# Will this change to a Trainium2 kernel pass its check?

The kernel runs 3 model parts in a row (tinystar, lstm, stablelm) on the 8 cores of one Trainium2 chip. It is written with Tile and Bass and kept as a source tree under src/, which a build step joins into one file. The check builds it, runs it in the instruction-level simulator with the race detector on, and compares the outputs with a reference. The source before the change passes.

## The change

~~~diff
--- a/src/duet.py
+++ b/src/duet.py
@@ -65,27 +65,28 @@
             steps.run(lanes, arena, c, ls, n, self.exchange, self.turn(5), pieces, sends)
             if n == 3:
                 norm.power(lanes, c, sl, self.exchange.cc.last_trigger)
-        with Section(lanes, "last_rows") as s:
+        with Section(lanes, "queries") as s:
             s.act.mark(lanes.nc.scalar.activation(c.spark[:], c.minus_half[:], Act.Exp))
             s.done(s.act, c.spark, c.minus_half)
+            self.stream.pump(s, len(self.stream.loads) - self.stream.sent)
             heads.spread(s, self.arena, self.c, self.sl)
-            self.stream.pump(s, len(self.stream.loads) - self.stream.sent)
-            self.project(3)(s)
+        self.decode()
         outputs.rows(self.exchange, ls, 3)
         outputs.store_tokens()
         outputs.store_rows()
-        self.decode()
         for half in range(2):
             self.exchange.gather(sl.mixall[half][:].rearrange("p r u b -> p r (u b)"), sl.mixt[half][:].rearrange("p u b -> p (u b)"))
         for half in range(2):
             output.run(lanes, arena, c, sl, half)
-        self.exchange.gather(sl.y2all[:], sl.y2[:])
+            rows = slice(half * 64, half * 64 + 64)
+            self.exchange.gather(sl.y2all[rows], sl.y2[rows])
     def decode(self):
         with Section(self.lanes, "decode") as s:
             d = attend.Decode(s, self.arena, self.c, self.sl)
             d.prepare()
             for g in range(4):
                 d.scores(g)
+            self.project(3)(s)
             for g in range(4):
                 d.rows(g)
                 d.top(g)
--- a/src/schedule.py
+++ b/src/schedule.py
@@ -14,7 +14,7 @@
 from src.tinystar import layers as tinystar
 from src.tinystar import load as tinystar_load
 from src.tinystar.plan import Plan as TinystarPlan
-SENDS = 2 + STEPS + STEPS + 1 + 1 + STEPS // 2 + 2 + 1
+SENDS = 2 + STEPS + STEPS + 1 + 1 + STEPS // 2 + 2 + 2
 def all_loads(ins, c, ts, ls, sl):
     first, second = tinystar_load.loads(ins, ts, 0), tinystar_load.loads(ins, ts, 1)
     halves = stablelm_load.cache(sl.keys, ins["stablelm_k_past"], 2)
@@ -49,5 +49,7 @@
                 stablelm_load.columns(s, arena, c, sl, 4)
         tinystar.run(lanes, arena, c, ts, stream, exchange, ins, between, before_last, keys)
         Duet(lanes, arena, c, ls, sl, keys, stream, exchange).run(ts.x, outputs)
-    nc.sync.dma_start(out=outs[2][:, :], in_=sl.y2all[:].rearrange("b r n -> b (r n)"))
+    for half in range(2):
+        rows = slice(half * 64, half * 64 + 64)
+        nc.sync.dma_start(out=outs[2][rows, :], in_=sl.y2all[rows].rearrange("b r n -> b (r n)"))
 
--- a/src/stablelm/plan.py
+++ b/src/stablelm/plan.py
@@ -36,7 +36,9 @@
         self.turned = late.take("sl_turned", [P, GROUPS, P], F32)
         self.back = late.take("sl_back", [P, GROUPS, P], BF16)
         self.weights = late.take("sl_weights", [P, GROUPS, P], BF16)
-        self.px = [late.take(f"sl_px{g}", [P, 2, 8, PER], BF16) for g in range(GROUPS)]
+        self.px = [late.take(f"sl_px{g}", [P, 2, 8, PER], BF16) for g in range(GROUPS - 1)]
+        self.px.append(arena.region("act", skip=43904).take("sl_px3", [P, 2, 8, PER], BF16))
+        late.take("sl_gap", [P, 2, 8, PER], BF16)
         self.y2all = late.take("sl_y2all", [P, 8, OWN], BF16)
         self.ht = arena.region("act", skip=26112).take("sl_ht", [P, KT, P], BF16)
         late = arena.region("act", skip=26112)
~~~

## Review

The change moves projection 3 into the decode section, splits the last gather by half, and moves sl_px3 to region act at skip 43904. What does src/duet.py hold around the changed sections?

~~~text
$ cat -n src/duet.py | sed -n '1,80p'
1	from src.common import norm
2	from src.common.order import Section
3	from src.common.types import Act
4	from src.lstm import cell, project, start, steps
5	from src.stablelm import attend, heads, load, output
6	class Duet:
7	    def __init__(self, lanes, arena, c, ls, sl, keys, stream, exchange):
8	        self.lanes, self.arena, self.c, self.ls, self.sl, self.stream, self.exchange = lanes, arena, c, ls, sl, stream, exchange
9	        self.keys = keys
10	        self.own = [lanes.dma(f"own{i}") for i in range(5)]
11	    def turn(self, n):
12	        return lambda s: self.keys.turn(s, n)
13	    def pump(self, n):
14	        return lambda s: self.stream.pump(s, n)
15	    def drive(self, i, quarters, step=(0, 1)):
16	        return lambda s: cell.drive(s, self.arena, self.c, self.ls, i, quarters, step)
17	    def second_drive(self, s):
18	        s.pe.wait(s.dve, s.dve.n)
19	        self.drive(0, range(4), (1,))(s)
20	    def by_step(self, n):
21	        return lambda s: s.give(("inputs", n // 2), s.dve, cell.by_step(s, s.dve, self.ls, n // 2, n % 2))
22	    def own_inputs(self, i):
23	        def piece(s):
24	            s.sp.wait(s.dve, s.dve.n)
25	            project.own_columns(s, self.c, self.ls, i, self.own[i])
26	        return piece
27	    def project(self, i):
28	        return lambda s: project.pair(s, self.arena, self.c, self.ls, i, 7)
29	    def first_rows(self, s):
30	        project.first_rows(s, self.arena, self.c, self.ls, 6)
31	    def statistics(self, s):
32	        heads.statistics(s, self.sl)
33	        load.own_input(s, self.c, self.sl, self.own[4])
34	    def turned(self, s):
35	        heads.turned(s, self.arena, self.c, self.sl)
36	    def qkv(self, part):
37	        return lambda s: heads.project(s, self.arena, self.c, self.sl, part)
38	    def rotate(self, s):
39	        heads.rotate(s, self.sl)
40	    def pieces(self):
41	        low, high = (0, 1), (2, 3)
42	        return (
43	            (self.pump(2), self.second_drive, self.own_inputs(0), self.by_step(2), self.by_step(3), self.drive(1, low), self.turn(3)),
44	            (self.pump(2), self.own_inputs(1), self.drive(1, high), self.turn(6)),
45	            (self.pump(2), self.project(0), self.first_rows, self.by_step(4), self.by_step(5), self.drive(2, low)),
46	            (self.pump(2), self.own_inputs(2), self.drive(2, high), self.statistics, self.turn(5)),
47	            (self.pump(2), self.by_step(6), self.by_step(7), self.drive(3, low), self.turned),
48	            (self.pump(2), self.own_inputs(3), self.drive(3, high), self.qkv(0), self.turn(3)),
49	            (self.pump(2), self.project(1), self.qkv(1)),
50	            (self.pump(2), self.project(2), self.qkv(2), self.rotate),
51	        )
52	    def sends(self):
53	        ls, sl, gather = self.ls, self.sl, self.exchange.gather
54	        inputs = lambda n: lambda: start.send_inputs(ls, self.exchange, n)
55	        rows = lambda i: lambda: self.outputs.rows(self.exchange, ls, i)
56	        tokens = lambda: self.outputs.tokens(self.exchange, ls)
57	        return ((inputs(4),), (inputs(5),), (lambda: gather(sl.x[:], ls.first[:]), inputs(6)), (inputs(7),), (rows(0),), (), (rows(1),),
58	                (rows(2), tokens))
59	    def run(self, x, outputs):
60	        self.outputs = outputs
61	        lanes, arena, c, ls, sl = self.lanes, self.arena, self.c, self.ls, self.sl
62	        start.turned(lanes, arena, c, ls, x, self.exchange)
63	        start.start_state(lanes, arena, c, ls)
64	        for n, (pieces, sends) in enumerate(zip(self.pieces(), self.sends())):
65	            steps.run(lanes, arena, c, ls, n, self.exchange, self.turn(5), pieces, sends)
66	            if n == 3:
67	                norm.power(lanes, c, sl, self.exchange.cc.last_trigger)
68	        with Section(lanes, "last_rows") as s:
69	            s.act.mark(lanes.nc.scalar.activation(c.spark[:], c.minus_half[:], Act.Exp))
70	            s.done(s.act, c.spark, c.minus_half)
71	            heads.spread(s, self.arena, self.c, self.sl)
72	            self.stream.pump(s, len(self.stream.loads) - self.stream.sent)
73	            self.project(3)(s)
74	        outputs.rows(self.exchange, ls, 3)
75	        outputs.store_tokens()
76	        outputs.store_rows()
77	        self.decode()
78	        for half in range(2):
79	            self.exchange.gather(sl.mixall[half][:].rearrange("p r u b -> p r (u b)"), sl.mixt[half][:].rearrange("p u b -> p (u b)"))
80	        for half in range(2):
~~~

Lines 68 to 79 show project(3) before rows(3) and decode after the stores. The change puts project.pair(…, 3, 7) between d.scores and d.rows. What does src/stablelm/plan.py place in each region, and where does skip 43904 fall in region act?

~~~text
$ cat -n src/stablelm/plan.py | sed -n '1,75p'
1	from src.common.types import BF16, F32, P
2	from src.stablelm.config import BATCH, CHUNK, GROUPS, HALF, HEADS, KT, OWN, PER, ROT, RUN
3	KB = 1024
4	VALUES = (("ring", 18 * KB), ("ring", 27 * KB), ("ring", 36 * KB), ("ring", 45 * KB), ("raw", 0), ("ring", 0), ("ring", 54 * KB), ("raw", 8 * KB))
5	class Plan:
6	    def __init__(self, arena):
7	        const = arena.region("const", skip=14 * KB + 512)
8	        self.rows = const.take("sl_rows", [2 * KT, P], BF16)
9	        self.vec = const.take("sl_vec", [P, 2 * KT], F32)
10	        self.bias = const.take("sl_bias", [1, 3 * OWN], BF16)
11	        self.cs16 = const.take("sl_cs16", [P, 4, ROT], BF16)
12	        self.cs = const.take("sl_cs", [P, 4, ROT], F32)
13	        self.stack = const.take("sl_stack", [P, OWN // HEADS], BF16)
14	        self.place = const.take("sl_place", [P, PER], F32)
15	        self.quarter = const.take("sl_quarter", [P, GROUPS], F32)
16	        self.w = [arena.region("ring", skip=skip * KB).take(f"sl_w{n}", [P, KT, OWN], BF16) for n, skip in (("q", 0), ("k", 9), ("v", 54))]
17	        self.w_o = arena.region("ring", skip=9 * KB).take("sl_w_o", [P, KT, OWN], BF16)
18	        keys = arena.region("keys")
19	        self.keys = [keys.take(f"sl_k{i}", [P, CHUNK, RUN], BF16) for i in range(BATCH // CHUNK)]
20	        self.values = [arena.region(name, skip=skip).take(f"sl_v{i}", [P, CHUNK, RUN], BF16) for i, (name, skip) in enumerate(VALUES)]
21	        early = arena.region("act")
22	        self.x = early.take("sl_x", [P, 8, P], BF16)
23	        self.xown = early.take("sl_xown", [P, OWN], BF16)
24	        self.st = early.take("sl_st", [P, 2, 6], F32)
25	        self.mv = early.take("sl_mv", [P, 2], F32)
26	        self.rstd = early.take("sl_rstd", [P, 1], F32)
27	        self.stat = early.take("sl_stat", [P, 8, GROUPS], F32)
28	        early = arena.region("act", skip=3 * KB)
29	        self.qkv = early.take("sl_qkv", [P, 3 * OWN], F32)
30	        self.rot = early.take("sl_rot", [P, 2, 8 * 2 * ROT], F32)
31	        self.qd = early.take("sl_qd", [P, HEADS, P], BF16)
32	        self.qx = early.take("sl_qx", [P, 8, BATCH], BF16)
33	        self.xn = arena.region("act", skip=43904).take("sl_xn", [P, HALF], BF16)
34	        late = arena.region("act", skip=12 * KB)
35	        self.quarters = late.take("sl_quarters", [P, GROUPS, P], F32)
36	        self.turned = late.take("sl_turned", [P, GROUPS, P], F32)
37	        self.back = late.take("sl_back", [P, GROUPS, P], BF16)
38	        self.weights = late.take("sl_weights", [P, GROUPS, P], BF16)
39	        self.px = [late.take(f"sl_px{g}", [P, 2, 8, PER], BF16) for g in range(GROUPS)]
40	        self.y2all = late.take("sl_y2all", [P, 8, OWN], BF16)
41	        self.ht = arena.region("act", skip=26112).take("sl_ht", [P, KT, P], BF16)
42	        late = arena.region("act", skip=26112)
43	        self.m1 = late.take("sl_m1", [P, HEADS, P], BF16)
44	        self.mix32 = late.take("sl_mix32", [P, OWN], F32)
45	        self.mixb = late.take("sl_mixb", [P, OWN], BF16)
46	        self.mixt = [late.take(f"sl_mixt{i}", [P, 2, P // 2], BF16) for i in range(2)]
47	        self.y2 = late.take("sl_y2", [P, OWN], BF16)
48	        self.conv = late.take("sl_conv", [P, 2, P], F32)
49	        self.mixall = [late.take(f"sl_mixall{i}", [P, 8, 2, P // 2], BF16) for i in range(2)]
~~~

Plan line 33 shows sl_xn at act skip 43904, where the change also puts sl_px3. Sizes need the constants. What values do BATCH, GROUPS, OWN, PER, HALF, ROT and KT have in src/stablelm/config.py?

~~~text
$ cat -n src/stablelm/config.py | sed -n '1,40p'
1	BATCH, D, HEADS, E, PAST = 128, 2048, 4, 64, 128
2	HALF = D // 2
3	KT = D // 128
4	OWN = HEADS * E
5	RUN = 4 * E
6	GROUPS, PER = 4, 32
7	CHUNK = 16
8	ROT = 8
9	EPS = 1e-6
10	SCALE = 0.125
~~~

sl_xn at 43904 shares bytes with the moved sl_px3; others in act are not yet known. Which lines under src/lstm define regions and tiles?

~~~text
$ grep -rnE 'region\(|\.take\(|skip' src/lstm
src/lstm/cell.py:23:                             skip_group_check=True)
src/lstm/cell.py:25:                                skip_group_check=True)
src/lstm/cell.py:34:                                    stop=k == KT - 1, skip_group_check=True)
src/lstm/cell.py:60:    s.hand(s.dve, p.gate, p.prod, *p.cell, skip=1)
src/lstm/plan.py:5:        early = arena.region("act", skip=3072)
src/lstm/plan.py:6:        self.xt = [early.take(f"ls_xt{n}", [P, 8, FT * PER], BF16) for n in range(STEPS)]
src/lstm/plan.py:7:        act = arena.region("act", skip=12 * 1024)
src/lstm/plan.py:8:        self.state = [act.take(f"ls_state{i}", [P, 2, KT, SEQS], BF16) for i in range(4)]
src/lstm/plan.py:9:        self.h0t = act.take("ls_h0t", [P, KT, SEQS], BF16)
src/lstm/plan.py:10:        self.xs = [act.take(f"ls_xs{i}", [P, 2, FT, SEQS], BF16) for i in range(4)]
src/lstm/plan.py:11:        self.xown = act.take("ls_xown", [P, STEPS, SEQS], BF16)
src/lstm/plan.py:12:        self.send = [act.take(f"ls_send{i}", [P, SEQS], BF16) for i in range(2)]
src/lstm/plan.py:13:        self.cell = [act.take(f"ls_cell{i}", [P, SEQS], F32) for i in range(2)]
src/lstm/plan.py:14:        self.gate = act.take("ls_gate", [P, 4, SEQS], F32)
src/lstm/plan.py:15:        self.prod = act.take("ls_prod", [P, 2, SEQS], F32)
src/lstm/plan.py:16:        self.xsend = act.take("ls_xsend", [P, STEPS, FT, PER], BF16)
src/lstm/plan.py:17:        self.yt = act.take("ls_yt", [P, 2, SEQS], BF16)
src/lstm/plan.py:18:        self.y1 = [act.take(f"ls_y1{i}", [SEQS, 2, P], BF16) for i in range(4)]
src/lstm/plan.py:19:        self.y0 = arena.region("act", skip=46080).take("y0", [P, FT * P], BF16)
src/lstm/plan.py:20:        const = arena.region("const", skip=11 * 1024)
src/lstm/plan.py:21:        self.w_own = const.take("ls_w_own", [P, KT, P], BF16)
src/lstm/plan.py:22:        self.b_in = const.take("ls_b_in", [1, 4 * P], BF16)
src/lstm/plan.py:23:        self.b_own = const.take("ls_b_own", [P, 1], F32)
src/lstm/plan.py:24:        raw = arena.region("raw")
src/lstm/plan.py:25:        self.w_in = raw.take("ls_w_in", [P, KT, 4 * P], BF16)
src/lstm/plan.py:26:        self.w_back = raw.take("ls_w_back", [P, KT, 4 * P], BF16)
src/lstm/plan.py:27:        self.h0 = [arena.region("ring", skip=(8 + 9 * i) * 1024).take(f"ls_h0{i}", [SEQS, HID // 2], BF16) for i in range(2)]
src/lstm/plan.py:28:        late = arena.region("ring", skip=62 * 1024)
src/lstm/plan.py:29:        self.c0 = late.take("ls_c0", [SEQS, P], BF16)
src/lstm/plan.py:30:        self.b_row = late.take("ls_b_row", [1, P], BF16)
src/lstm/plan.py:31:        self.first = late.take("ls_first", [P, P], BF16)
~~~

The decode order after the change depends on the remainder of src/duet.py. Which steps follow d.scores in decode?

~~~text
$ cat -n src/duet.py | sed -n '78,125p'
78	        for half in range(2):
79	            self.exchange.gather(sl.mixall[half][:].rearrange("p r u b -> p r (u b)"), sl.mixt[half][:].rearrange("p u b -> p (u b)"))
80	        for half in range(2):
81	            output.run(lanes, arena, c, sl, half)
82	        self.exchange.gather(sl.y2all[:], sl.y2[:])
83	    def decode(self):
84	        with Section(self.lanes, "decode") as s:
85	            d = attend.Decode(s, self.arena, self.c, self.sl)
86	            d.prepare()
87	            for g in range(4):
88	                d.scores(g)
89	            for g in range(4):
90	                d.rows(g)
91	                d.top(g)
92	                d.weigh(g)
93	                if g:
94	                    d.spread(g - 1)
95	            d.spread(3)
96	            for g in range(3):
97	                d.mix(g)
98	            d.new_weights(0)
99	            d.new_weights(1)
100	            d.take(0)
101	            d.take(1)
102	            d.finish(0)
103	            d.mix(3)
104	            d.take(2)
105	            d.take(3)
106	            d.finish(1)
~~~

The moved project(3) calls project.pair with bank 7. Which PSUM bank, engines, tiles and waits does src/lstm/project.py use there?

~~~text
$ cat -n src/lstm/project.py | sed -n '1,80p'
1	import concourse.bass as bass
2	from src.common import moves
3	from src.common.types import P, Alu
4	from src.lstm.config import FT, KT, SEQS
5	def own_columns(s, c, p, i, lane):
6	    src = p.xs[i][:, :, bass.ds(c.pid % FT, 1), :].rearrange("p t f b -> p t (f b)")
7	    s.load(lane, p.xown[:, 2 * i:2 * i + 2, :], src, p.xown, p.xs[i])
8	def pair(s, arena, c, p, i, bank):
9	    nc = s.lanes.nc
10	    ps = arena.bank(bank)[:, 0:2 * SEQS]
11	    s.claim(s.pe, bank)
12	    for k in range(KT):
13	        last = nc.tensor.matmul(ps, lhsT=p.w_own[:, k, :], rhs=p.state[i][:, :, k, :], start=k == 0, stop=k == KT - 1)
14	    n = s.pe.mark(last)
15	    s.dve.wait(s.pe, n)
16	    n = s.dve.mark(nc.vector.scalar_tensor_tensor(p.yt[:].rearrange("p t b -> p (t b)"), ps, p.b_own[:, 0:1],
17	                                                  p.xown[:, 2 * i:2 * i + 2, :].rearrange("p t b -> p (t b)"), Alu.add, Alu.add))
18	    s.pe.wait(s.dve, n)
19	    ps = arena.bank16(bank)[0:SEQS, 0:2 * P]
20	    n = moves.turn(s, c, ps, [p.yt[:, t, :] for t in range(2)])
21	    s.give(bank, s.act, moves.copy_after(s, s.act, p.y1[i][:].rearrange("p t u -> p (t u)"), ps, (s.pe, n)))
22	    s.done(s.pe, p.w_own, p.state[i], p.yt, c.ident, arena.pairs[bank // 2])
23	    s.done(s.dve, p.yt, p.b_own, p.xown, arena.pairs[bank // 2])
24	    s.hand(s.act, p.y1[i])
25	    s.done(s.act, arena.pairs[bank // 2])
26	def first_rows(s, arena, c, p, bank):
27	    ps = arena.bank16(bank)[:, 0:P]
28	    s.claim(s.pe, bank)
29	    n = moves.turn(s, c, ps, [p.yt[:].rearrange("p t b -> p (t b)")[:, 0:P]])
30	    s.give(bank, s.dve, moves.copy_after(s, s.dve, p.first[:], ps, (s.pe, n)))
31	    s.done(s.pe, p.yt)
32	    s.hand(s.dve, p.first)
~~~

Plan line 35 to 40 give quarters at 12288 and px0 at 18432, while src/lstm/plan.py line 7 starts state[0] at 12288 too, so project(3) may read state[3], xown or yt after d.prepare. What are SEQS, KT and STEPS for those offsets?

~~~text
$ cat -n src/lstm/config.py | sed -n '1,30p'
1	STEPS, SEQS, HID = 8, 96, 1024
2	KT = HID // 128
3	FT = 6
4	FIRST_I, PER = 32, 12
5	GATES = (0, 1, 3, 2)
6	IN, FORGET, OUT, CELL = range(4)
7	PITCH = 256
8	EARLY = 4
~~~

Project.pair uses s.claim, s.give, s.hand and s.done. How does Section in src/common/order.py define them?

~~~text
$ cat -n src/common/order.py | sed -n '1,80p'
1	class Lane:
2	    def __init__(self, engine, sem):
3	        self.engine, self.sem, self.n, self.seen = engine, sem, 0, {}
4	    def mark(self, inst, by=1):
5	        inst.then_inc(self.sem, by)
6	        self.n += by
7	        return self.n
8	    def wait(self, other, n):
9	        if n > self.seen.get(other, 0):
10	            self.engine.wait_ge(other.sem, n)
11	            self.seen[other] = n
12	    def wait_self(self):
13	        self.wait(self, self.n)
14	class Lanes:
15	    def __init__(self, tc):
16	        nc = tc.nc
17	        self.tc, self.nc = tc, nc
18	        self.pe = Lane(nc.tensor, tc.alloc_semaphore("lane_pe"))
19	        self.act = Lane(nc.scalar, tc.alloc_semaphore("lane_act"))
20	        self.dve = Lane(nc.vector, tc.alloc_semaphore("lane_dve"))
21	        self.pool = Lane(nc.gpsimd, tc.alloc_semaphore("lane_pool"))
22	        self.sp = Lane(nc.sync, None)
23	        self.dmas = []
24	    def dma(self, name):
25	        lane = Lane(None, self.tc.alloc_semaphore(name))
26	        self.dmas.append(lane)
27	        return lane
28	class Section:
29	    def __init__(self, lanes, name):
30	        self.lanes, self.name, self.keys, self.credits, self.arrivals = lanes, name, {}, {}, {}
31	        self.ends, self.hands = {}, []
32	        self.pe, self.act, self.dve, self.pool, self.sp = lanes.pe, lanes.act, lanes.dve, lanes.pool, lanes.sp
33	    def _all(self):
34	        return [self.pe, self.act, self.dve, self.pool, self.sp, *self.lanes.dmas]
35	    def __enter__(self):
36	        for lane in self._all():
37	            lane.n, lane.seen = 0, {}
38	        self.guard = self.lanes.tc.tile_critical(name=self.name, done=self.keys)
39	        self.guard.__enter__()
40	        return self
41	    def done(self, lane, *tensors):
42	        self.ends.setdefault(lane, {}).update((t.name, t) for t in tensors)
43	    def hand(self, lane, *tensors, skip=0):
44	        self.hands.append((lane, lane.n + skip, tensors))
45	    def give(self, what, lane, n=None):
46	        self.credits.setdefault(what, []).append((lane, lane.n if n is None else n))
47	    def claim(self, lane, *what):
48	        for one in what:
49	            for other, n in self.credits.pop(one, ()):
50	                lane.wait(other, n)
51	    def arrived(self, lane, tensor):
52	        for dma, n in self.arrivals.get(tensor.name, ()):
53	            lane.wait(dma, n)
54	    def load(self, lane, out, in_, *tensors, engine=None, run=None):
55	        cap = {"max_dma_last_dim": run} if run else {}
56	        n = lane.mark((engine or self.lanes.nc.sync).dma_start(out=out, in_=in_, **cap), 16)
57	        if tensors:
58	            self.done(lane, *tensors)
59	        return n
60	    def __exit__(self, *args):
61	        if args[0] is None:
62	            for lane, n, tensors in self.hands:
63	                self.keys.setdefault((lane.sem, min(n, lane.n)), []).extend(t[:] for t in tensors)
64	            for lane in self._all():
65	                if lane.n:
66	                    self.keys.setdefault((lane.sem, lane.n), []).extend(t[:] for t in self.ends.get(lane, {}).values())
67	        return self.guard.__exit__(*args)
~~~

project.pair uses bank 7. What do attend.py's mix, new_weights, take and finish read, write and wait for?

~~~text
$ cat -n src/stablelm/attend.py | sed -n '74,140p'
74	    def mix(self, g):
75	        s, nc, p = self.s, self.nc, self.p
76	        s.claim(s.pe, 4 + g)
77	        for lane, n in self.spreads[g].items():
78	            s.pe.wait(lane, n)
79	        ps = self.arena.bank(4 + g)[:, 0:8 * PER]
80	        for b in range(g * PER, (g + 1) * PER):
81	            values, at = p.values[b // CHUNK], b % PER * 8
82	            s.arrived(s.pe, values)
83	            for pair in range(2):
84	                last = nc.tensor.matmul(ps[:, at:at + 8], lhsT=values[:, b % CHUNK, pair * P:(pair + 1) * P], rhs=p.px[g][:, pair, :, b % PER],
85	                                        start=at == 0 and pair == 0, stop=b % PER == PER - 1 and pair == 1, skip_group_check=True)
86	        self.mixed[g] = s.pe.mark(last)
87	        s.done(s.pe, p.px[g], self.arena.pairs[2 + g // 2], *p.values[2 * g:2 * g + 2])
88	    def take(self, g):
89	        s, p = self.s, self.p
90	        src = self.arena.bank(4 + g)[:, 0:8 * PER].rearrange("p (b h s) -> p s h b", h=HEADS, s=2)
91	        counts = []
92	        for t, lane in enumerate((s.act, s.dve)):
93	            rows = slice(t * E, (t + 1) * E)
94	            counts.append((lane, moves.copy_after(s, lane, p.m1[rows, :, g * PER:(g + 1) * PER], src[rows, t], (s.pe, self.mixed[g]))))
95	            s.done(lane, p.m1, self.arena.pairs[2 + g // 2])
96	        self.taken[g] = counts
97	    def new_weights(self, half):
98	        rows = slice(half * 64, half * 64 + 64)
99	        self.s.dve.wait_self()
100	        self.regrouped = regroup(self.s, self.p, self.arena.bank(2 + half), self.p.stat[:, 5, :], self.p.stat[:, 6, :], half, rows)
101	    def finish(self, half):
102	        s, nc, p = self.s, self.nc, self.p
103	        rows = slice(half * 64, half * 64 + 64)
104	        for lane, n in (*self.taken[2 * half], *self.taken[2 * half + 1]):
105	            s.pe.wait(lane, n)
106	        ps = self.arena.bank(half)[rows, 0:OWN]
107	        for h in range(HEADS):
108	            last = nc.tensor.matmul(ps[:, h * E:(h + 1) * E], lhsT=p.m1[:, h, rows], rhs=p.stack[:], start=h == 0, stop=h == 3, skip_group_check=True)
109	        n = s.pe.mark(last)
110	        heads = lambda t: t.rearrange("p (h e) -> p h e", e=E)
111	        new = heads(p.qkv[rows, 2 * OWN:])
112	        s.dve.wait_self()
113	        s.dve.mark(nc.vector.tensor_tensor(heads(p.mix32[rows, :]), new, p.stat[rows, 6, :].unsqueeze(2).to_broadcast([64, HEADS, E]), Alu.mult))
114	        s.dve.wait_self()
115	        s.dve.wait(s.pe, n)
116	        n = s.dve.mark(nc.vector.tensor_tensor(p.mixb[rows, :], p.mix32[rows, :], ps, Alu.add))
117	        s.pe.wait(s.dve, n)
118	        out = self.arena.bank16(2 + half)[:, 0:P]
119	        n = moves.turn(s, self.c, out, [p.mixb[rows, u * P:(u + 1) * P] for u in range(2)], rows)
120	        moves.copy_after(s, s.dve, p.mixt[half][:].rearrange("p u b -> p (u b)"), out, (s.pe, n))
121	        s.done(s.pe, p.m1, p.stack, p.mixb, self.c.ident, *self.arena.pairs[0:2])
122	        s.hand(s.dve, p.mixt[half])
123	        s.done(s.dve, p.mix32, p.mixb, p.stat, p.qkv, *self.arena.pairs[0:2])
~~~

Act offsets from the printed plans: state[3] is 21504 to 24576 (12288+3*3072), px2 ends at 21504, y1[3] ends at 43904, so px3 at 43904 to 44928 clears them; old px3 did not. Bank 7 is given back with a credit on s.act's copy and claimed by mix(3). The gather count and the split rows matter next. Where are class Exchange, gather and SENDS defined in src/?

~~~text
$ grep -rnE 'class Exchange|class Outputs|def gather|SENDS|def rows|def store_|def tokens|last_trigger|y2all|sl\.y2|p\.y2' src
src/duet.py:67:                norm.power(lanes, c, sl, self.exchange.cc.last_trigger)
src/duet.py:82:        self.exchange.gather(sl.y2all[:], sl.y2[:])
src/outputs.py:4:class Outputs:
src/outputs.py:11:    def tokens(self, exchange, ls):
src/outputs.py:13:    def rows(self, exchange, ls, i):
src/outputs.py:15:    def store_tokens(self):
src/outputs.py:17:    def store_rows(self):
src/tinystar/start.py:10:def rows_beyond(nc, p):
src/schedule.py:17:SENDS = 2 + STEPS + STEPS + 1 + 1 + STEPS // 2 + 2 + 1
src/schedule.py:41:    buffers = [*(t[:] for t in (*ts.kvall, *ls.xt, *ls.state, sl.x, *sl.mixall, sl.y2all)), *outputs.buffers()]
src/schedule.py:43:    with Exchange(tc, SENDS, buffers) as exchange:
src/schedule.py:52:    nc.sync.dma_start(out=outs[2][:, :], in_=sl.y2all[:].rearrange("b r n -> b (r n)"))
src/common/exchange.py:2:class Exchange:
src/common/exchange.py:13:    def gather(self, every, mine, pattern="R p f -> S p R f", hold=False):
src/stablelm/output.py:15:        s.dve.mark(nc.vector.tensor_tensor(p.y2[rows, :], p.xown[rows, :], ps, Alu.add))
src/stablelm/output.py:20:        s.done(s.dve, p.y2, p.xown, arena.pairs[2])
src/stablelm/plan.py:40:        self.y2all = late.take("sl_y2all", [P, 8, OWN], BF16)
src/stablelm/attend.py:27:    def rows(self, g):
~~~

y2all is gathered by half of its rows after the change. How does Exchange in src/common/exchange.py hold buffers, count sends, wait and receive?

~~~text
$ cat -n src/common/exchange.py | sed -n '1,60p'
1	from src.common.types import GROUPS
2	class Exchange:
3	    def __init__(self, tc, sems, buffers):
4	        self.tc, self.used = tc, 0
5	        self.open = tc.collective(replica_groups=GROUPS, shared_outs=buffers, sems=sems)
6	    def __enter__(self):
7	        self.cc = self.open.__enter__()
8	        return self
9	    def __exit__(self, *args):
10	        if args[0] is None:
11	            assert self.used == len(self.cc.sems), f"{self.used} sends"
12	        return self.open.__exit__(*args)
13	    def gather(self, every, mine, pattern="R p f -> S p R f", hold=False):
14	        sem = self.cc.sems[self.used]
15	        self.used += 1
16	        inc = self.cc.remote_dma_broadcast_einops(every, mine, remote_sem=sem, repeat=pattern)
17	        self.cc.wait_inc(sem, inc, acquire=[every], block_collective=hold)
~~~

SENDS rises from 27 (2+8+8+1+1+4+2+1) to 28 with the second y2 gather, matching the two calls, so the count assertion in Exchange holds. Lines 15 and 20 of src/stablelm/output.py write sl.y2 rows and declare them done. Which rows does run(half) write, from which buffers, and with which banks?

~~~text
$ cat -n src/stablelm/output.py | sed -n '1,40p'
1	from src.common.order import Section
2	from src.common.types import P, Alu
3	from src.common.warm import warm
4	from src.stablelm.config import KT, OWN
5	WARM = 8
6	def run(lanes, arena, c, p, half):
7	    nc = lanes.nc
8	    rows = slice(half * 64, half * 64 + 64)
9	    with Section(lanes, f"output{half}") as s:
10	        ps = arena.bank(4 + half)[rows, 0:OWN]
11	        for k in range(KT):
12	            last = nc.tensor.matmul(ps, lhsT=p.mixall[half][:, k // 2, k % 2, :], rhs=p.w_o[:, k, :], start=k == 0, stop=k == KT - 1)
13	        n = s.pe.mark(last)
14	        s.dve.wait(s.pe, n)
15	        s.dve.mark(nc.vector.tensor_tensor(p.y2[rows, :], p.xown[rows, :], ps, Alu.add))
16	        if half == 0:
17	            warm(s, arena, 6, c.ident[:], p.w_o[:, 0:2, :], WARM)
18	            s.done(s.pe, c.ident)
19	        s.done(s.pe, p.w_o, p.mixall[half], arena.pairs[2])
20	        s.done(s.dve, p.y2, p.xown, arena.pairs[2])
~~~

A new hazard: y2all spans 22528 to 26624 (22528+8*256*2), m1 starts at 26112, so y2all rank 7 (22528+7*512=26112) shares 512 bytes with m1, and half 0 may now be sent before a peer's finish(1). Does the check report a race between y2all of half 0 and m1?

## Verdict

1. The change moves project(3) into decode, sl_px3 to act 43904, and gathers y2 by halves.
2. Memory: state[3] is 21504 to 24576 (12288+3*3072); px2 ends at 21504 and y1[3] at 43904, so px3 at 43904 to 44928 clears them.
3. Bank 7: project.py 21 gives 7 and attend.py 76 claims it.
4. SENDS 28 matches two gathers, so the count assertion in Exchange holds.
5. The heaviest: y2all (22528 to 26624) meets m1 (from 26112) in rank 7's 512 bytes. Before, the one y2 gather followed output1, which needs mixall[1] from every core, hence each finish(1).
6. Now half 0 follows output0, which needs mixall[0] alone; exchange.py 17 leaves hold False, and Section passes done= in order.py 38.
7. Thus rank 7 may write rows 0 to 63 of a peer's m1 before that peer's take(2) or finish(1) is past (duet.py 104 to 106). Nothing read orders these.
8. How the detector treats remote writes was not seen; likely a data race.

Forecast: data race.

## The check

~~~text
tile_stack_tinystar_lstm_stablelm.py: 35 modules, 1531 lines
E   concourse.bass_interp.WorkerRaceCondition: Worker process crashed during simulation: 1 (exit code 1), 2 (exit code 1), 3 (exit code 1), 4 (exit code 1), 5 (exit code 1), 6 (exit code 1), 7 (exit code 1)
E   Worker 1 raised bass_rust.RaceCondition: Multi-core race on timed_kernel/sl_y2all_227: prior op issued by core 0, current op issued by core 7 (detected on core 0)
E   WRITE(timed_kernel/sl_y2all_227) without proper synchronization with prior op READ(timed_kernel/sl_m1_229) which is core 0 PE instruction #2231, but this WRITE is only synchronized with core 0 PE instructions through #2165.
E   Prior Instruction I-4036 :  PE Matmult out=[dt.float32@banks01_set+66112:[[1024, 64], [1, 64]]] in=[dt.bfloat16@timed_kernel/sl_stack_184_set:[[64, 128], [1, 64]], dt.bfloat16@timed_kernel/sl_m1_229_set+192:[[512, 128], [1, 64]]] start_tensor_calc=False stop_tensor_calc=False tile_size=(128, 64) tile_position=(0, 64)  layer=timed_kernel
E   Current Instruction I-4099 :  PL RemoteDMABroadcastHostgenTriggerAnt wait:S[DMAHOSTGEN3_88]>=96 out=[dt.bfloat16@timed_kernel/sl_y2all_227_set:[[2048, 64], [1, 2048]]] in=[dt.bfloat16@timed_kernel/sl_y2_234_set:[[256, 64], [1, 256]]] contiguous_bytes=512 remote_sem=143 remote_sem_name=collective_26_88 local_sem_update=SyncUpdate(sync_type='semaphore', id=157, ant_name='DMAHOSTGEN3_88', update_mode='sem-add-imm', update_value=16, update_reg=None) src_stride_d=0 src_stride_i=262144 src_stride_j=0 dst_stride_s=512 dst_stride_i=262144 dst_stride_j=0 dim_i=64 dim_j=1 dst_shared=False cce=0 cce_dtype=0 replica_group_size=8 port_peer_only=False  layer=timed_kernel
E   Prior READ AP: PhysicalAccessPattern(ap=[[512, 128], [1, 64]], offset=192, dtype=dt.bfloat16, dynamic_ap_info=None, memref='timed_kernel/sl_m1_229', memsetref='timed_kernel/sl_m1_229_set', shape_register=None, bass_ap=None)
E   Current WRITE AP: PhysicalAccessPattern(ap=[[2048, 64], [1, 256]], offset=1792, dtype=dt.bfloat16, dynamic_ap_info=None, memref='timed_kernel/sl_y2all_227', memsetref='timed_kernel/sl_y2all_227_set', shape_register=None, bass_ap=None)
E   Shadow view of prior READ:279
E   Shadow view of current WRITE:3039
E   Prior Instruction Traceback:
E     File "test_sim_stack_tinystar_lstm_stablelm.py", line 1161, in test_tile_stack_tinystar_lstm_stablelm
E       _rtest()
E     File "test_sim_stack_tinystar_lstm_stablelm.py", line 867, in test_tile_stack_tinystar_lstm_stablelm
E       _ret = tile_stack_tinystar_lstm_stablelm_kernel(tc, ins, outs)
E     File "src/main.py:9, in tile_stack_tinystar_lstm_stablelm_kernel
E       schedule__run(tc, ins, outs)
E     File "src/schedule.py:51, in schedule__run
E       duet__Duet(lanes, arena, c, ls, sl, keys, stream, exchange).run(ts.x, outputs)
E     File "src/duet.py:73, in run
E       self.decode()
E     File "src/duet.py:107, in decode
E       d.finish(1)
E     File "src/stablelm/attend.py:108, in finish
E       last = nc.tensor.matmul(ps[:, h * stablelm_config__E:(h + 1) * stablelm_config__E], lhsT=p.m1[:, h, rows], rhs=p.stack[:], start=h == 0, stop=h == 3, skip_group_check=True)
E   Current Instruction Traceback:
E     File "test_sim_stack_tinystar_lstm_stablelm.py", line 1161, in test_tile_stack_tinystar_lstm_stablelm
E       _rtest()
E     File "test_sim_stack_tinystar_lstm_stablelm.py", line 867, in test_tile_stack_tinystar_lstm_stablelm
E       _ret = tile_stack_tinystar_lstm_stablelm_kernel(tc, ins, outs)
E     File "src/main.py:9, in tile_stack_tinystar_lstm_stablelm_kernel
E       schedule__run(tc, ins, outs)
E     File "src/schedule.py:51, in schedule__run
E       duet__Duet(lanes, arena, c, ls, sl, keys, stream, exchange).run(ts.x, outputs)
E     File "src/duet.py:82, in run
E       self.exchange.gather(sl.y2all[rows], sl.y2[rows])
E     File "src/common/exchange.py:16, in gather
E       inc = self.cc.remote_dma_broadcast_einops(every, mine, remote_sem=sem, repeat=pattern)
E     File "concourse/tile.py", line 989, in remote_dma_broadcast_einops
E     File "concourse/bass.py", line 830, in remote_dma_broadcast_einops
E   (The other workers' errors are in this exception's `raised`, and on stderr.)
1 failed
~~~

## Finding the cause

The run answered that WRITE of sl_y2all by core 7 races with core 0's READ of sl_m1 in finish(1), attend.py line 108. Which lines place sl_gap and y2all now, and would y2all without the gap end before 26112?

~~~text
$ cat -n src/stablelm/plan.py | sed -n '33,52p'
33	        self.xn = arena.region("act", skip=43904).take("sl_xn", [P, HALF], BF16)
34	        late = arena.region("act", skip=12 * KB)
35	        self.quarters = late.take("sl_quarters", [P, GROUPS, P], F32)
36	        self.turned = late.take("sl_turned", [P, GROUPS, P], F32)
37	        self.back = late.take("sl_back", [P, GROUPS, P], BF16)
38	        self.weights = late.take("sl_weights", [P, GROUPS, P], BF16)
39	        self.px = [late.take(f"sl_px{g}", [P, 2, 8, PER], BF16) for g in range(GROUPS - 1)]
40	        self.px.append(arena.region("act", skip=43904).take("sl_px3", [P, 2, 8, PER], BF16))
41	        late.take("sl_gap", [P, 2, 8, PER], BF16)
42	        self.y2all = late.take("sl_y2all", [P, 8, OWN], BF16)
43	        self.ht = arena.region("act", skip=26112).take("sl_ht", [P, KT, P], BF16)
44	        late = arena.region("act", skip=26112)
45	        self.m1 = late.take("sl_m1", [P, HEADS, P], BF16)
46	        self.mix32 = late.take("sl_mix32", [P, OWN], F32)
47	        self.mixb = late.take("sl_mixb", [P, OWN], BF16)
48	        self.mixt = [late.take(f"sl_mixt{i}", [P, 2, P // 2], BF16) for i in range(2)]
49	        self.y2 = late.take("sl_y2", [P, OWN], BF16)
50	        self.conv = late.take("sl_conv", [P, 2, P], F32)
51	        self.mixall = [late.take(f"sl_mixall{i}", [P, 8, 2, P // 2], BF16) for i in range(2)]
~~~

Without sl_gap (2*8*32*2=1024 bytes) y2all starts at 21504, where px2 ends, and ends at 25600 (21504+4096), below m1 at 26112; state[3] on those bytes is read by project(3), ahead of finish(0) on PE. Does the check pass once the gap is gone?

The message names the WRITE of sl_y2all by core 7 against the READ of sl_m1 by core 0's PE in finish(1), attend.py line 108. src/stablelm/plan.py lines 41 and 42 put y2all at 22528 to 26624, while line 45 starts m1 at 26112, so rank 7's 512 bytes lie on heads 0 and 1 of m1. The change gathers y2 of half 0 at duet.py line 82 right after output0. That needs mixall[0] from every core, thus each finish(0), but not mixall[1], thus not each finish(1); exchange.py line 17 passes block_collective=hold, False here. Core 7 may then write while core 0 still reads m1. The earlier single gather followed output1. The sl_gap line kept y2all on these bytes although px3 had left its place.

~~~diff
--- a/src/stablelm/plan.py
+++ b/src/stablelm/plan.py
@@ -38,7 +38,6 @@
         self.weights = late.take("sl_weights", [P, GROUPS, P], BF16)
         self.px = [late.take(f"sl_px{g}", [P, 2, 8, PER], BF16) for g in range(GROUPS - 1)]
         self.px.append(arena.region("act", skip=43904).take("sl_px3", [P, 2, 8, PER], BF16))
-        late.take("sl_gap", [P, 2, 8, PER], BF16)
         self.y2all = late.take("sl_y2all", [P, 8, OWN], BF16)
         self.ht = arena.region("act", skip=26112).take("sl_ht", [P, KT, P], BF16)
         late = arena.region("act", skip=26112)
~~~

The check likely passes: y2all then lies at 21504 to 25600, clear of m1 at 26112 and px2 below 21504. The bytes it shares with state[3] were last read by project(3), which precedes finish(0) on PE, and each half's gather follows every core's finish(0).

~~~text
tile_stack_tinystar_lstm_stablelm.py: 35 modules, 1530 lines
Relative error of output 0 in the simulator: 4.693e-03
Relative error of output 1 in the simulator: 4.977e-03
Relative error of output 2 in the simulator: 6.113e-03
1 passed
~~~

## Why

In src/stablelm/plan.py the changed kernel places sl_y2all at act bytes 22528 to 26624 and sl_m1 from 26112, so rank 7's 512 bytes of sl_y2all lie on heads 0 and 1 of sl_m1. src/duet.py gathers half 0 of y2 after output0, which reads mixall[0] and not mixall[1]; a peer's finish(1) may then still be reading sl_m1. The run raised RaceCondition: core 7's WRITE of sl_y2all against core 0's PE READ of sl_m1 in finish(1). Deleting sl_gap, which moved sl_y2all to 21504 to 25600, made the check pass; no run put the single gather back into the changed kernel, so the gather's timing is not isolated.

In these versions, sl_y2all sharing bytes with sl_m1 held with one gather after both output sections and failed with a gather after output0, while the split gathers held once the bytes were apart.

Read before the verdict: src/duet.py:1-80, src/stablelm/plan.py:1-75, src/stablelm/config.py:1-40, src/duet.py:78-125, src/lstm/project.py:1-80, src/lstm/config.py:1-30, src/common/order.py:1-80, src/stablelm/attend.py:74-140, src/common/exchange.py:1-60, src/stablelm/output.py:1-40.
